# Will this change to a Trainium2 kernel pass its check?

The kernel runs 3 model parts in a row (pe, gru, lumina) on the 8 cores of one Trainium2 chip. It is written with Tile and Bass and kept as a source tree under src/, which a build step joins into one file. The check builds it, runs it in the instruction-level simulator with the race detector on, and compares the outputs with a reference. The source before the change passes.

## The change

~~~diff
--- a/src/gru/drive.py
+++ b/src/gru/drive.py
@@ -1,6 +1,6 @@
 from src.gru import config as c
 R, Z, N = 0, 1, 2
-BLOCK, BANKS = 384, (0, 1, 2, 3, 4, 7)
+BLOCK, BANKS = 384, (0, 1, 2, 5, 7, 0)
 def rows(g):
     return slice(32 * g, 32 * g + 32)
 def selectors(nc, t, k, s):
@@ -13,9 +13,8 @@
     if b == 0:
         for ticket in tk["w_in"]:
             stream.need(pe, ticket)
-    if b in (3, 4):
-        s.hm.wait(pe, 1)
-        s.hl.wait(pe, 2)
+    if b == 5:
+        s.dv.wait(pe, 1)
     at = BLOCK * b
     out = a.bank(BANKS[b], BLOCK, rows=slice(0, 96))
     for q in range(c.K):
--- a/src/gru/load.py
+++ b/src/gru/load.py
@@ -13,18 +13,18 @@
     k["w_back"] = chunked(ins["gru_w_back"], t["w_back"], stream, sp)
     k["gw_o"] = chunked(ins["gru_w_o"], t["gw_o"], stream, sp)
     return k
+def first(nc, t, ins, stream):
+    sp = nc.sync
+    return {"gh0": [stream.load(sp, t["gh0"][32 * g : 32 * g + 16, :], ins["gru_h0"][:, c.W * g : c.W * g + c.W]) for g in range(c.FOLD)],
+            "gb": [stream.load(sp, t["gdrz"][96:97, :], ins["gru_b_in"][0:1536].partition_broadcast(1)),
+                   stream.load(sp, t["gdn"][96:97, :], ins["gru_b_in"][1536:2304].partition_broadcast(1))]}
 def small(nc, t, ins, stream):
     sp = nc.sync
-    k = {"gh0": [stream.load(sp, t["gh0"][32 * g : 32 * g + 16, :], ins["gru_h0"][:, c.W * g : c.W * g + c.W]) for g in range(c.FOLD)]}
-    k["gb_o"] = [stream.load(sp, t["gb_o"][:, :], ins["gru_b_o"][:].partition_broadcast(64))]
-    k["gb_ol"] = []
+    k = {"gb_o": [stream.load(sp, t["gb_o"][:, :], ins["gru_b_o"][:].partition_broadcast(64))], "gb_ol": []}
     for g in range(4):
         at = c.OUT_W * (g % 2)
         k["gb_ol"].append(stream.load(sp, t["gb_ol"][32 * g : 32 * g + 32, :], ins["gru_b_o"][at : at + c.OUT_W].partition_broadcast(32)))
     return k
 def last_rows(nc, t, stream):
     return [stream.load(nc.sync, t["gxl"][32 * g : 32 * g + 32, :], t["y_g"][64:96, c.OUT_W * (g % 2) : c.OUT_W * (g % 2) + c.OUT_W]) for g in range(4)]
-def bias(nc, t, ins, stream):
-    return {"gb": [stream.load(nc.sync, t["gdrz"][96:97, :], ins["gru_b_in"][0:1536].partition_broadcast(1)),
-                   stream.load(nc.sync, t["gdn"][96:97, :], ins["gru_b_in"][1536:2304].partition_broadcast(1))]}
 
--- a/src/gru/plan.py
+++ b/src/gru/plan.py
@@ -8,7 +8,7 @@
     "gxT": ("D", 38656, (128, 8, 96), BF),
     "gsel": ("D", 40192, (97, 6, 32), BF),
     "gdrz": ("D", 55296, (97, 1536), BF),
-    "gdn": ("D", 19456, (97, 768), BF),
+    "gdn": ("D", 25600, (97, 768), BF),
     "gh": ("D", 40960, (128, 192), F32),
     "gh0": ("D", 41728, (128, 192), BF),
     "gzh": ("D", 42112, (128, 192), BF),
--- a/src/gru/section.py
+++ b/src/gru/section.py
@@ -13,11 +13,12 @@
     done = {}
     a.used.clear()
     with tc.tile_critical(name="gru", done=done):
-        tk |= load.bias(nc, t, ins, stream)
         tk["gxl"] = load.last_rows(nc, t, stream)
         e = iter(range(mlp.M))
+        for b in range(3):
+            drive.all_rows(nc, a, t, s, stream, tk, b)
         drive.first_state(nc, a, t, k, s, stream, tk)
-        for b in range(6):
+        for b in range(3, 6):
             drive.all_rows(nc, a, t, s, stream, tk, b)
         down_e(nc, a, t, s, e, 5)
         for gate in (0, 2, 1):
--- a/src/pe/mlp_section.py
+++ b/src/pe/mlp_section.py
@@ -10,13 +10,14 @@
     done = {}
     a.used.clear()
     with tc.tile_critical(name="pe_mlp", done=done):
+        row = stream.load(nc.sync, t["modrow"][:, :], every.rearrange("r o (c p) -> (r o c) p", p=128))
         s.gm.wait(nc.sync, 1)
-        tk |= gru_load.small(nc, t, ins, stream)
-        row = stream.load(nc.sync, t["modrow"][:, :], every.rearrange("r o (c p) -> (r o c) p", p=128))
+        tk |= gru_load.first(nc, t, ins, stream)
         s.up.wait(nc.sync, mlp.M // 2)
         tk |= gru_load.w_in(nc, t, ins, stream)
         s.up.wait(nc.sync, mlp.M)
         tk |= gru_load.weights(nc, t, ins, stream)
+        tk |= gru_load.small(nc, t, ins, stream)
         for m in range(mlp.M):
             mlp.up(nc, a, t, s, stream, tk, m)
             if m == 24:
--- a/src/schedule.py
+++ b/src/schedule.py
@@ -34,19 +34,21 @@
         tk = front.section(tc, a, t, k, ins, stream)
         tc.no_sync_barrier()
         load.own_rows(nc, t, ins)
+        pid = nc.sync.partition_id()
         attention_true_max.again(tc, a, t, k)
-        return tk
-    tk = exchange.scatter(tc, [(t["recv"][:, :, :], t["send"][:, :, :])], body=before_mix)
+        return tk, (pid, nc.scalar.partition_id())
+    tk, (pid, pid_act) = exchange.scatter(tc, [(t["recv"][:, :, :], t["send"][:, :, :])], body=before_mix)
     back.section(tc, a, t, k, ins, stream, tk)
     every = mod.gather(tc, t)
     mlp_section.section(tc, a, t, k, ins, stream, tk, every)
     tc.no_sync_barrier()
-    pid, pid_act = nc.sync.partition_id(), nc.scalar.partition_id()
     y0, y1 = pe_out.buffers(nc), gru_out.buffer(nc)
     to_first(tc, pe_out.sends_g(t, y0[0]), [y0[0][:, :]], "y0")
     tc.no_sync_barrier()
-    exchange.gather(tc, t["hn_all"][:, :, :, :], t["hn_own"][:, :, :], "R p q i -> S p R q i", hold=True,
-                    body=lambda: gru_section.section(tc, a, t, k, ins, stream, tk, every))
+    def before_norm():
+        tc.no_sync_barrier()
+        gru_section.section(tc, a, t, k, ins, stream, tk, every)
+    exchange.gather(tc, t["hn_all"][:, :, :, :], t["hn_own"][:, :, :], "R p q i -> S p R q i", hold=True, body=before_norm)
     tc.no_sync_barrier()
     to_first(tc, pe_out.sends_e(t, y0[1]) + gru_out.sends(t, y1), [y0[1][:, :], y1[:, :]], "y1")
     flag = l_true_max.load_flag(nc, t)
~~~

## Review

The change moves PSUM banks, the place of gdn, the load order on the sync queue, and the waits in all_rows. This look lists the files of src/: which files hold the memory plan, the semaphores and the GRU section that the change touches?

~~~text
$ wc -l src/*
     1 src/NAME
   206 src/build.py
    50 src/common/arena.py
    15 src/common/attend.py
    51 src/common/consts.py
    22 src/common/exchange.py
    18 src/common/first.py
    17 src/common/norm.py
     4 src/common/order.py
    13 src/common/rope.py
    45 src/common/sems.py
    23 src/common/stream.py
    15 src/common/turns.py
     4 src/common/warm.py
     4 src/gru/config.py
    52 src/gru/drive.py
    29 src/gru/load.py
    49 src/gru/out.py
    27 src/gru/plan.py
    79 src/gru/recur.py
    93 src/gru/section.py
    40 src/lumina/attention.py
    34 src/lumina/attention_true_max.py
    26 src/lumina/bound.py
     6 src/lumina/config.py
    37 src/lumina/fold.py
    41 src/lumina/ln.py
    44 src/lumina/load.py
    49 src/lumina/mlp.py
    41 src/lumina/mod.py
     9 src/lumina/out.py
    72 src/lumina/plan.py
    28 src/lumina/proj.py
    68 src/lumina/qkv.py
    90 src/lumina/sections.py
    20 src/lumina/tables.py
     8 src/main.py
    94 src/pe/attention.py
    50 src/pe/attention_true_max.py
    49 src/pe/back.py
     9 src/pe/config.py
   119 src/pe/front.py
    62 src/pe/ln_a.py
    94 src/pe/ln_m.py
    42 src/pe/load.py
    63 src/pe/mlp.py
    47 src/pe/mlp_section.py
    13 src/pe/out.py
    65 src/pe/plan.py
    37 src/pe/proj.py
   122 src/pe/qkv.py
    64 src/schedule.py
  2360 total
~~~

The list shows the GRU files src/gru/drive.py, load.py, plan.py, section.py and recur.py, and src/common/sems.py. This look opens the whole of src/gru/drive.py: which waits guard all_rows, first_state and the banks before the change?

~~~text
$ cat -n src/gru/drive.py | sed -n '1,52p'
1	from src.gru import config as c
2	R, Z, N = 0, 1, 2
3	BLOCK, BANKS = 384, (0, 1, 2, 3, 4, 7)
4	def rows(g):
5	    return slice(32 * g, 32 * g + 32)
6	def selectors(nc, t, k, s):
7	    s.se.up(nc.vector.memset(t["gsel"][:, :, :], 0.0))
8	    s.se.wait(nc.vector, 1)
9	    nc.vector.memset(t["gsel"][96:97, :, :], 1.0)
10	    s.se.up(nc.vector.tensor_copy(t["gsel"][0:96, :, 0:16], k.ident[0:96, 0:96].rearrange("p (t i) -> p t i", t=c.STEPS)))
11	def all_rows(nc, a, t, s, stream, tk, b):
12	    pe = nc.tensor
13	    if b == 0:
14	        for ticket in tk["w_in"]:
15	            stream.need(pe, ticket)
16	    if b in (3, 4):
17	        s.hm.wait(pe, 1)
18	        s.hl.wait(pe, 2)
19	    at = BLOCK * b
20	    out = a.bank(BANKS[b], BLOCK, rows=slice(0, 96))
21	    for q in range(c.K):
22	        last = pe.matmul(out, lhsT=t["gxT"][:, q, :], rhs=t["w_in"][:, q, at : at + BLOCK], start=q == 0, stop=q == c.K - 1)
23	    s.pb.up(last)
24	def driven(t, at, w):
25	    return t["gdrz"][:, at : at + w] if at < 1536 else t["gdn"][:, at - 1536 : at - 1536 + w]
26	def store_all(nc, a, t, s, b):
27	    src, out = a.bank(BANKS[b], BLOCK, rows=slice(0, 96)), driven(t, BLOCK * b, BLOCK)[0:96]
28	    if b % 2:
29	        s.pb.wait(nc.scalar, b + 1)
30	        s.da.up(nc.scalar.copy(out, src))
31	    else:
32	        s.pb.wait(nc.vector, b + 1)
33	        s.dv.up(nc.vector.tensor_copy(out, src))
34	def share(nc, a, t, s, stream, tk, step, gate):
35	    pe = nc.tensor
36	    for ticket in tk["gb"]:
37	        stream.need(pe, ticket)
38	    (s.r, s.z, s.t2)[gate].wait(pe, step)
39	    s.dv.wait(pe, gate + 1)
40	    s.da.wait(pe, gate + 1)
41	    for g in range(c.FOLD):
42	        pe.matmul(a.bank(gate, c.W, rows(g)), lhsT=t["gsel"][:, step, :], rhs=driven(t, c.D * gate + c.W * g, c.W), start=True, stop=gate == 2, skip_group_check=True)
43	def first_state(nc, a, t, k, s, stream, tk):
44	    for ticket in tk["gh0"]:
45	        stream.need(nc.tensor, ticket)
46	    s.h.wait(nc.tensor, 1)
47	    s.pt.up(turn(nc, a, t["gh0"], k, True, True))
48	def turn(nc, a, part, k, start, stop):
49	    nc.tensor.matmul(a.bank(3, 128), lhsT=part[:, 0:128], rhs=k.ident, start=start, stop=stop, skip_group_check=True)
50	    for half in range(2):
51	        last = nc.tensor.matmul(a.bank(4, 128, rows=slice(64 * half, 64 * half + 64)), lhsT=part[:, 128:192], rhs=k.ident, start=start, stop=stop, skip_group_check=True)
52	    return last
~~~

drive.py lines 16 to 18 show that blocks 3 and 4 wait on hm and hl because turn, lines 49 to 51, uses banks 3 and 4. The new order puts blocks 3, 4 and 5 in banks 5, 7 and 0. This look opens src/gru/section.py: in what order do store_all, down_e and the first shares follow, and which engine issues them?

~~~text
$ cat -n src/gru/section.py | sed -n '1,80p'
1	from src.common.sems import Sems, close
2	from src.common.warm import warm
3	from src.gru import config as c
4	from src.gru import drive, load, out, recur
5	from src.lumina import fold, ln
6	from src.lumina import load as l_load
7	from src.pe import mlp
8	FREES = (5, 11, 17, 19)
9	def section(tc, a, t, k, ins, stream, tk, every):
10	    nc = tc.nc
11	    s = Sems(tc, "g", own="ho fin", pe="pb pt pr pz pn pe pl dn fm ht bt", act="r z n hl da", dve="dv h t1 t2 zh om on hm yp yl fy y st fi fo hr",
12	             pool="kp rs rv rp")
13	    done = {}
14	    a.used.clear()
15	    with tc.tile_critical(name="gru", done=done):
16	        tk |= load.bias(nc, t, ins, stream)
17	        tk["gxl"] = load.last_rows(nc, t, stream)
18	        e = iter(range(mlp.M))
19	        drive.first_state(nc, a, t, k, s, stream, tk)
20	        for b in range(6):
21	            drive.all_rows(nc, a, t, s, stream, tk, b)
22	        down_e(nc, a, t, s, e, 5)
23	        for gate in (0, 2, 1):
24	            drive.share(nc, a, t, s, stream, tk, 0, gate)
25	        for step in range(c.STEPS):
26	            for gate in (0, 2, 1):
27	                recur.state_share(nc, a, t, s, stream, tk, step, gate)
28	            if step + 1 < c.STEPS:
29	                drive.share(nc, a, t, s, stream, tk, step + 1, 0)
30	                down_e(nc, a, t, s, e, 1)
31	                drive.share(nc, a, t, s, stream, tk, step + 1, 2)
32	            else:
33	                out.early(nc, a, t, s, stream, tk)
34	            recur.turn_state(nc, a, t, k, s, step, "zh")
35	            if step + 1 < c.STEPS:
36	                drive.share(nc, a, t, s, stream, tk, step + 1, 1)
37	            recur.turn_state(nc, a, t, k, s, step, "on")
38	            down_e(nc, a, t, s, e, 2 if step + 1 < c.STEPS else 0)
39	        out.last(nc, a, t, s)
40	        s.pb.wait(nc.sync, 6)
41	        tk |= l_load.gate_up(nc, t, ins, stream)
42	        tk["lw_o"] = []
43	        for part in range(3):
44	            s.dn.wait(nc.sync, part + 1)
45	            tk["lw_o"] += l_load.w_o(nc, t, ins, stream, part)
46	        s.dn.wait(nc.sync, 4)
47	        tk |= l_load.rows(nc, t, every, stream)
48	        recur.store_rest(nc, a, t, s, 0)
49	        for b in (1, 3, 5):
50	            drive.store_all(nc, a, t, s, b)
51	        for step in range(c.STEPS):
52	            recur.gates(nc, a, t, s, step)
53	            recur.store_rest(nc, a, t, s, step + 1)
54	        for ticket in tk["gh0"]:
55	            stream.need(nc.vector, ticket)
56	        s.h.up(nc.vector.tensor_copy(t["gh"][:, :], t["gh0"][:, :]))
57	        recur.store_main(nc, a, t, s, 0)
58	        for b in (0, 2, 4):
59	            drive.store_all(nc, a, t, s, b)
60	        for step in range(c.STEPS):
61	            recur.products(nc, a, t, s, step)
62	            recur.store_main(nc, a, t, s, step + 1)
63	        out.add_last(nc, a, t, s)
64	        s.yl.wait(nc.vector, 1)
65	        ln.stats(nc, t, s, t["gyl"][:, :])
66	        out.add_early(nc, a, t, s)
67	        down_e(nc, a, t, s, e, 5)
68	        ln.mix(nc, a, t, k, s, 2)
69	        ln.unmix(nc, a, t, s, 2)
70	        for n in range(1, 6):
71	            recur.keep(nc, t, s, n)
72	        out.residuals(nc, t, s, stream, tk)
73	        ln.rstd(nc, t, k, s)
74	        ln.normalize_first(nc, t, s)
75	        down_e(nc, a, t, s, e, 5)
76	        ln.transpose(nc, a, t, k, s, t["lh1"], 2, 3)
77	        ln.store(nc, a, t, s, t["hn_own"][:, :, :], 2, 3)
78	        down_e(nc, a, t, s, e, mlp.M)
79	        s.z.wait(nc.tensor, c.STEPS)
80	        s.dn.up(mlp.spread_e(nc, a, t, stream, tk))
~~~

section.py shows down_e and share with gate 0 right after the blocks, while lines 49 and 50 let scalar store block 5. Hazards: bank 0 (share against store of block 5), banks 5 and 7, gdn at its new place, early gb rows. This look opens src/pe/mlp.py: which banks do its up, down_e and spread functions write, and what do they wait on?

~~~text
$ cat -n src/pe/mlp.py | sed -n '1,63p'
1	from concourse import mybir
2	from src.pe import config as c
3	AF = mybir.ActivationFunctionType
4	ALU = mybir.AluOpType
5	M = c.HIDDEN // 128
6	UP_BANKS = (0, 1, 4, 5)
7	CHUNKS = (6, 7, 0, 1, 2, 3, 4, 5)
8	def up(nc, a, t, s, stream, tk, m):
9	    pe = nc.tensor
10	    half, at = m // 16, 128 * (m % 16)
11	    if m % 16 == 0:
12	        for ticket in tk["w_up", half]:
13	            stream.need(pe, ticket)
14	    s.ge.wait(pe, m - 3)
15	    ps = a.bank(UP_BANKS[m % 4], 160)
16	    for ch in range(c.K):
17	        last = pe.matmul(ps, lhsT=t[f"w_up{half}"][:, ch, at : at + 128], rhs=t["h2T"][:, ch, :], start=ch == 0, stop=ch == c.K - 1)
18	    s.up.up(last)
19	def gelu(nc, a, t, s, m):
20	    s.up.wait(nc.scalar, m + 1)
21	    s.ge.up(nc.scalar.activation(t["hid"][:, m, :], a.bank(UP_BANKS[m % 4], 160), AF.Gelu_apprx_tanh, bias=t["vec"][:, 16 + m : 17 + m]))
22	def down_g(nc, a, t, s, stream, tk, i):
23	    ch = CHUNKS[i]
24	    s.yt.wait(nc.tensor, i - 1)
25	    out = g_part(a, i)
26	    for m in range(M):
27	        s.ge.wait(nc.tensor, m + 1)
28	        stream.need(nc.tensor, tk["w_down"][m // 4])
29	        last = nc.tensor.matmul(out, lhsT=t["w_down"][:, m, 128 * ch : 128 * ch + 128], rhs=t["hid"][:, m, 0:96], start=m == 0, stop=m == M - 1, skip_group_check=True)
30	    s.dn.up(last)
31	def g_part(a, i):
32	    return a.bank(2 + i % 2, 96, at=96 * (i // 2))
33	def finish_g(nc, a, t, s, i):
34	    ch = CHUNKS[i]
35	    s.dn.wait(nc.vector, i + 1)
36	    s.xm.wait(nc.vector, 2)
37	    s.yt.up(nc.vector.scalar_tensor_tensor(t["gxT"][:, ch, :], g_part(a, i), t["vec"][:, 48 + ch : 49 + ch], t["xT"][:, ch, :], ALU.mult, ALU.add))
38	def turn_back(nc, a, t, k, s, which):
39	    s.ge.wait(nc.tensor, M)
40	    for i in which:
41	        ch = CHUNKS[i]
42	        s.yt.wait(nc.tensor, i + 1)
43	        last = nc.tensor.transpose(a.bank_bf(4, 128, rows=slice(0, 96), at=128 * ch), t["gxT"][:, ch, :], k.ident)
44	    s.yr.up(last)
45	def store_rows(nc, a, t, s):
46	    s.yr.wait(nc.scalar, s.yr.count())
47	    s.y.up(nc.scalar.copy(t["y_g"][:, :], a.bank_bf(4, 1024, rows=slice(0, 96))))
48	def down_e(nc, a, t, i):
49	    for n in range(2):
50	        last = nc.tensor.matmul(a.bank(6, rows=slice(64 * n, 64 * n + 64)), lhsT=t["hid"][:, i, 96:160], rhs=t["w_down"][:, i, 512 * n : 512 * n + 512], start=i == 0, stop=False, skip_group_check=True)
51	    return last
52	def spread_e(nc, a, t, stream, tk):
53	    for ticket in (tk["row"]["ls_m"], tk["row"]["b_down"]):
54	        stream.need(nc.tensor, ticket)
55	    for x, bank in (("b_down", 6), ("ls_m", 1)):
56	        for n in range(2):
57	            last = nc.tensor.matmul(a.bank(bank, rows=slice(64 * n, 64 * n + 64)), lhsT=t["ones"][0:1, 0:64], rhs=t[x][:, 512 * n : 512 * n + 512], start=bank == 1, stop=True, skip_group_check=True)
58	    return last
59	def finish_e(nc, a, t, s):
60	    v = nc.vector
61	    s.fy.wait(v, s.fy.up(v.tensor_copy(t["tmp_e"][:, :], a.bank(1))))
62	    s.fy.wait(v, s.fy.up(v.tensor_tensor(out=t["tmp_e"][:, :], in0=a.bank(6), in1=t["tmp_e"][:, :], op=ALU.mult)))
63	    s.y.up(v.tensor_tensor(out=t["y_e"][:, :], in0=t["xb_e"][:, :], in1=t["tmp_e"][:, :], op=ALU.add))
~~~

mlp.py line 50 puts down_e in bank 6 alone. Line 47 of mlp.py has scalar reading bank 4. This look opens src/gru/recur.py: which banks do state_share, turn_state, gates and the stores use, and what waits stand before them?

~~~text
$ cat -n src/gru/recur.py | sed -n '1,79p'
1	from concourse import mybir
2	from src.gru import config as c
3	from src.gru.drive import N, R, Z, rows, turn
4	AF = mybir.ActivationFunctionType
5	ALU = mybir.AluOpType
6	def state_share(nc, a, t, s, stream, tk, step, gate):
7	    pe = nc.tensor
8	    if step == 0 and gate == 0:
9	        for ticket in tk["w_back"]:
10	            stream.need(pe, ticket)
11	    if gate == 0:
12	        s.hm.wait(pe, step + 1)
13	        s.hl.wait(pe, 2 * step + 2)
14	    at = c.D * gate
15	    for q in range(c.K):
16	        for g in range(c.FOLD):
17	            out = a.bank(gate, c.W, rows(g), at=c.W if gate == 2 else 0)
18	            last = pe.matmul(out, lhsT=t["ghT"][:, step, q, :], rhs=t["w_back"][:, q, at + c.W * g : at + c.W * g + c.W],
19	                             start=gate == 2 and q == 0, stop=q == c.K - 1, skip_group_check=True)
20	    (s.pr, s.pz, s.pn)[gate].up(last)
21	def gates(nc, a, t, s, step):
22	    s.pr.wait(nc.scalar, step + 1)
23	    s.t1.wait(nc.scalar, step)
24	    s.r.up(nc.scalar.activation(t["gr"][:, :], a.bank(R, c.W), AF.Sigmoid))
25	    s.pz.wait(nc.scalar, step + 1)
26	    s.om.wait(nc.scalar, step)
27	    s.z.up(nc.scalar.activation(t["gz"][:, :], a.bank(Z, c.W), AF.Sigmoid))
28	    s.t2.wait(nc.scalar, step + 1)
29	    s.on.wait(nc.scalar, step)
30	    s.n.up(nc.scalar.activation(t["gn"][:, :], t["gt"][:, :], AF.Tanh))
31	def products(nc, a, t, s, step):
32	    v = nc.vector
33	    s.r.wait(v, step + 1)
34	    s.pn.wait(v, step + 1)
35	    s.n.wait(v, step)
36	    s.t1.up(v.tensor_tensor(out=t["gt"][:, :], in0=a.bank(N, c.W, at=c.W), in1=t["gr"][:, :], op=ALU.mult))
37	    s.t1.wait(v, step + 1)
38	    s.t2.up(v.tensor_tensor(out=t["gt"][:, :], in0=a.bank(N, c.W), in1=t["gt"][:, :], op=ALU.add))
39	    s.z.wait(v, step + 1)
40	    s.h.wait(v, step + 1)
41	    s.pt.wait(v, step + 1)
42	    s.zh.up(v.tensor_tensor(out=t["gzh"][:, :], in0=t["gz"][:, :], in1=t["gh"][:, :], op=ALU.mult))
43	    s.om.up(v.tensor_scalar(t["gom"][:, :], t["gz"][:, :], -1.0, 1.0, ALU.mult, ALU.add))
44	    s.n.wait(v, step + 1)
45	    s.om.wait(v, step + 1)
46	    s.on.up(v.tensor_tensor(out=t["gon"][:, :], in0=t["gom"][:, :], in1=t["gn"][:, :], op=ALU.mult))
47	def turn_state(nc, a, t, k, s, step, which):
48	    if which == "zh":
49	        s.zh.wait(nc.tensor, step + 1)
50	        turn(nc, a, t["gzh"], k, True, False)
51	    else:
52	        s.on.wait(nc.tensor, step + 1)
53	        s.pt.up(turn(nc, a, t["gon"], k, False, True))
54	def cut(x):
55	    return x.rearrange("p (g i) -> p g i", g=c.FOLD)
56	def store_main(nc, a, t, s, n):
57	    s.pt.wait(nc.vector, n + 1)
58	    if n < c.STEPS:
59	        s.hm.up(nc.vector.tensor_copy(t["ghT"][:, n, 0:4, :], cut(a.bank(3, 128))))
60	        if n:
61	            s.on.wait(nc.vector, n)
62	            s.h.up(nc.vector.tensor_tensor(out=t["gh"][:, :], in0=t["gzh"][:, :], in1=t["gon"][:, :], op=ALU.add))
63	    else:
64	        s.hm.up(nc.vector.tensor_copy(t["glast"][:, 0:4, 16:32], cut(a.bank(3, 128))[:, :, 0:16]))
65	def store_rest(nc, a, t, s, n):
66	    s.pt.wait(nc.scalar, n + 1)
67	    for half in range(2):
68	        p = slice(64 * half, 64 * half + 64)
69	        src = cut(a.bank(4, 128, rows=p))[:, half::2, :]
70	        if n < c.STEPS:
71	            s.hl.up(nc.scalar.copy(t["ghT"][p, n, 4:6, :], src))
72	        else:
73	            s.hl.up(nc.scalar.copy(t["glast"][p, 4:6, 16:32], src[:, :, 0:16]))
74	def keep(nc, t, s, n):
75	    s.hm.wait(nc.gpsimd, n + 1)
76	    s.hl.wait(nc.gpsimd, 2 * n + 2)
77	    src = t["ghT"][:, n, :, 0:16]
78	    out = t["gtr"][:, :, 16 * n - 16 : 16 * n] if n < 5 else t["glast"][:, :, 0:16]
79	    s.kp.up(nc.gpsimd.tensor_copy(out, src))
~~~

The meaning of the waits in recur.py must be known. This look opens src/common/sems.py: does wait compare a count as at least or as equal, and does a wait for zero do nothing?

~~~text
$ cat -n src/common/sems.py | sed -n '1,45p'
1	ENGINES = {"pe": "tensor", "act": "scalar", "dve": "vector", "pool": "gpsimd"}
2	class Sem:
3	    def __init__(self, tc, name):
4	        self.sem = tc.alloc_semaphore(name)
5	        self.n = self.base = 0
6	        self.seen = {}
7	    def rebase(self):
8	        self.base = self.n
9	        return self
10	    def count(self):
11	        return self.n - self.base
12	    def up(self, inst, by=1):
13	        inst.then_inc(self.sem, by)
14	        self.n += by
15	        return self.count()
16	    def wait(self, engine, value):
17	        key = str(engine.engine)
18	        value += self.base
19	        if value > self.base and value > self.seen.get(key, 0):
20	            engine.wait_ge(self.sem, value)
21	            self.seen[key] = value
22	class Sems:
23	    banks = {}
24	    @classmethod
25	    def start(cls):
26	        cls.banks.clear()
27	    def __init__(self, tc, section, own="", **by_engine):
28	        for name in own.split():
29	            setattr(self, name, Sem(tc, f"{section}_{name}"))
30	        for engine, names in by_engine.items():
31	            bank = self.banks.setdefault(engine, [])
32	            for i, name in enumerate(names.split()):
33	                if i == len(bank):
34	                    bank.append(Sem(tc, f"{engine}_{i}"))
35	                assert not hasattr(self, name), name
36	                setattr(self, name, bank[i].rebase())
37	def close(nc, a, s, done, engines, early=(), dram=(), most=None, late=()):
38	    named = [n for _, names in early for n in names]
39	    for sem, names in early:
40	        done[(sem.sem, sem.n)] = a.whole(*names)
41	    if most:
42	        done[(most.sem, most.n)] = a.touched(*named, *late)
43	    for e in engines.split():
44	        s.fin.up(getattr(nc, ENGINES[e]).drain(fusable=True))
45	    done[(s.fin.sem, s.fin.n)] = (a.whole(*late) if most else a.touched(*named)) + list(dram)
~~~

The waits are at-least. The new plan moves gdn to offset 25600 of group D. This look opens src/gru/plan.py: which GRU tensors are placed near 25600 to 27136 and where does gdrz lie in the same group?

~~~text
$ cat -n src/gru/plan.py | sed -n '1,27p'
1	from src.common.arena import BF, F32
2	PLAN = {
3	    "w_in": ("B", 0, (128, 6, 2304), BF),
4	    "w_back": ("B", 27648, (128, 6, 2304), BF),
5	    "gw_o": ("B", 55296, (128, 6, 768), BF),
6	    "gtr": ("D", 27136, (128, 6, 64), BF),
7	    "gb_ol": ("D", 27904, (128, 384), BF),
8	    "gxT": ("D", 38656, (128, 8, 96), BF),
9	    "gsel": ("D", 40192, (97, 6, 32), BF),
10	    "gdrz": ("D", 55296, (97, 1536), BF),
11	    "gdn": ("D", 19456, (97, 768), BF),
12	    "gh": ("D", 40960, (128, 192), F32),
13	    "gh0": ("D", 41728, (128, 192), BF),
14	    "gzh": ("D", 42112, (128, 192), BF),
15	    "gon": ("D", 42496, (128, 192), BF),
16	    "ghT": ("D", 43008, (128, 6, 6, 32), BF),
17	    "gr": ("D", 45312, (128, 192), F32),
18	    "gz": ("D", 46080, (128, 192), F32),
19	    "gt": ("D", 49152, (128, 192), F32),
20	    "gn": ("D", 49920, (128, 192), F32),
21	    "glast": ("D", 50688, (128, 6, 32), BF),
22	    "gb_o": ("D", 51200, (64, 768), BF),
23	    "gom": ("D", 58368, (128, 192), F32),
24	    "gyp": ("D", 61440, (64, 768), BF),
25	    "gxl": ("D", 62976, (128, 384), BF),
26	    "gyl": ("D", 14336, (128, 384), BF),
27	}
~~~

The places of the PE tensors decide whether early loads overwrite live bytes. This look opens src/pe/plan.py: which tensors lie over bytes 25600 to 27136 and 55296 to 58368 of group D?

~~~text
$ cat -n src/pe/plan.py | sed -n '1,65p'
1	from src.common.arena import BF, F32, I32
2	PLAN = {
3	    "x": ("A", 0, (128, 10, 1024), BF),
4	    "hT": ("A", 20480, (128, 8, 1280), BF),
5	    "wraw": ("A", 40960, (128, 3, 8, 128), BF),
6	    "wqkv": ("A", 47104, (128, 3, 8, 128), BF),
7	    "hrow0": ("A", 53248, (128, 1024), BF),
8	    "hrow1": ("A", 55296, (128, 1024), BF),
9	    "hrow2": ("D", 30720, (128, 1024), BF),
10	    "qk0": ("A", 57344, (128, 2, 1280), BF),
11	    "csrow": ("A", 62464, (128, 2, 10, 32), BF),
12	    "w_down": ("A", 0, (128, 32, 1024), BF),
13	    "w_up0": ("B", 0, (128, 8, 2048), BF),
14	    "w_up1": ("B", 32768, (128, 8, 2048), BF),
15	    "w_o": ("C", 0, (128, 8, 1024), BF),
16	    "vec": ("D", 3136, (128, 64), F32),
17	    "lbd": ("D", 3776, (128, 8), F32),
18	    "gain": ("D", 3328, (128, 8), F32),
19	    "gb_a": ("D", 3424, (128, 2, 8), BF),
20	    "mv": ("D", 3456, (128, 16, 2), F32),
21	    "rs": ("D", 3584, (128, 16), F32),
22	    "beff": ("D", 3648, (128, 4), F32),
23	    "raw": ("D", 3680, (128, 2, 12), F32),
24	    "ksm": ("D", 3360, (128, 16), F32),
25	    "fm": ("D", 3808, (128, 8), F32),
26	    "flag": ("D", 3840, (1, 1), I32),
27	    "fmx": ("D", 2912, (128, 2, 3), F32),
28	    "cosT": ("D", 4096, (128, 1280), BF),
29	    "sinT": ("D", 6656, (128, 1280), BF),
30	    "Q": ("D", 9216, (128, 1280), BF),
31	    "K": ("D", 11776, (128, 1280), BF),
32	    "csdup": ("D", 19456, (128, 2, 10, 128), BF),
33	    "V": ("D", 14336, (128, 10, 192), BF),
34	    "bvrow": ("D", 18176, (128, 128), BF),
35	    "braw": ("D", 28672, (1, 3, 128), BF),
36	    "sq0": ("D", 25600, (128, 512), BF),
37	    "sq1": ("D", 26624, (128, 512), BF),
38	    "rope_tmp": ("D", 32768, (128, 2, 512), BF),
39	    "PT": ("D", 19456, (128, 3, 1024), BF),
40	    "nmx": ("D", 27648, (128, 10, 2), BF),
41	    "nmT": ("D", 28160, (128, 256), BF),
42	    "rc": ("D", 30720, (128, 2, 256), F32),
43	    "cl": ("D", 61440, (128, 2, 256), F32),
44	    "send": ("D", 34816, (128, 8, 160), BF),
45	    "recv": ("D", 37376, (128, 8, 160), BF),
46	    "xo_g": ("D", 39936, (96, 1024), BF),
47	    "xo_e": ("D", 41984, (128, 512), BF),
48	    "ls_a": ("D", 43008, (128, 1024), BF),
49	    "b_down": ("D", 46848, (1, 1024), BF),
50	    "b_o": ("D", 49152, (1, 1024), BF),
51	    "ls_m": ("D", 53248, (1, 1024), BF),
52	    "xb_g": ("D", 55296, (96, 1024), F32),
53	    "xb_e": ("D", 59392, (128, 512), F32),
54	    "h2T": ("D", 61440, (128, 8, 160), BF),
55	    "ones": ("D", 64000, (128, 128), BF),
56	    "vrow": ("D", 64256, (64, 128), BF),
57	    "hid": ("D", 4096, (128, 32, 160), BF),
58	    "lb_o": ("D", 19456, (1, 1024), BF),
59	    "xT": ("D", 19456, (128, 8, 96), F32),
60	    "tmp_e": ("D", 16640, (128, 512), F32),
61	    "h2_g": ("D", 25600, (96, 1024), BF),
62	    "h2_e": ("D", 27648, (128, 512), BF),
63	    "y_g": ("D", 28672, (96, 1024), BF),
64	    "y_e": ("D", 30720, (128, 512), BF),
65	}
~~~

sq0, sq1 and h2_g lie over the new gdn (sq1 ends at 27648), with xb_g over gdrz in 96 rows. This look opens src/lumina/plan.py: which tensors overlap 25600 to 27136 or 55296 to 58368?

~~~text
$ cat -n src/lumina/plan.py | sed -n '1,72p'
1	from src.common.arena import BF, F32, I32
2	EARLY = {
3	    "w_mod": ("A", 0, (128, 12, 1152), BF),
4	    "modv": ("D", 14336, (65, 384), F32),
5	    "bmod": ("D", 64512, (65, 384), BF),
6	    "lvrow": ("D", 18688, (12, 128), BF),
7	    "condb": ("D", 18944, (128, 12), BF),
8	    "lwraw": ("C", 0, (128, 12, 576), BF),
9	    "lgrow": ("C", 13824, (3, 128), BF),
10	    "lcs": ("C", 14080, (128, 2, 2, 32), BF),
11	    "lcsdup": ("C", 14336, (128, 2, 2, 128), BF),
12	    "modrow": ("C", 15360, (72, 128), F32),
13	    "cosL": ("C", 15872, (128, 256), BF),
14	    "sinL": ("D", 18944, (128, 256), BF),
15	    "modT": ("D", 15104, (128, 72), F32),
16	    "scaleT": ("D", 15392, (128, 72), F32),
17	    "modb": ("D", 15680, (128, 72), BF),
18	    "lbias": ("D", 3904, (128, 16), F32),
19	    "lgv": ("D", 3968, (128, 4), F32),
20	    "lraw": ("D", 4000, (128, 12), F32),
21	    "lmv": ("D", 4064, (128, 4), F32),
22	    "lbv": ("D", 64512, (1, 192), BF),
23	    "lgp": ("D", 64256, (1, 128), BF),
24	    "lgs": ("D", 3008, (1, 4), BF),
25	    "lsb": ("D", 2944, (128, 4), F32),
26	    "lflag": ("D", 2976, (1, 1), I32),
27	    "lwqkv": ("D", 31744, (128, 6, 576), BF),
28	}
29	PLAN = {
30	    "lw_oa": ("A", 0, (128, 8, 1536), BF),
31	    "lw_ob": ("A", 24576, (128, 4, 1536), BF),
32	    "lw_gate": ("B", 0, (128, 12, 512), BF),
33	    "lw_up": ("B", 12288, (128, 12, 512), BF),
34	    "lw_down": ("A", 36864, (128, 4, 1536), BF),
35	    "mod2": ("D", 4096, (128, 384), F32),
36	    "mod3": ("D", 5632, (128, 384), F32),
37	    "mod4": ("D", 7168, (128, 384), F32),
38	    "mod5": ("D", 8704, (128, 384), F32),
39	    "lt32": ("D", 10240, (128, 384), F32),
40	    "lxm": ("D", 11776, (128, 384), F32),
41	    "lh1": ("D", 15872, (128, 384), BF),
42	    "hn_own": ("A", 36864, (128, 6, 32), BF),
43	    "hn_all": ("D", 22528, (128, 8, 6, 32), BF),
44	    "hn2": ("A", 37248, (128, 6, 256), BF),
45	    "lqg": ("A", 40320, (128, 3, 256), BF),
46	    "lsq": ("A", 41856, (128, 3, 256), BF),
47	    "lq0": ("A", 43392, (128, 3, 256), BF),
48	    "lrs": ("A", 44928, (128, 3, 256), BF),
49	    "ltmp": ("A", 46464, (128, 3, 256), BF),
50	    "lrope": ("A", 48000, (128, 3, 256), BF),
51	    "lk2": ("A", 49536, (64, 256), BF),
52	    "lV": ("A", 50048, (128, 2, 320), BF),
53	    "lP": ("A", 51328, (128, 3, 2, 256), BF),
54	    "lln": ("B", 59392, (128, 768), F32),
55	    "lnmx": ("A", 54400, (128, 4), BF),
56	    "lnmT": ("A", 54432, (128, 256), BF),
57	    "lrc": ("A", 54944, (128, 3, 256), F32),
58	    "lsend": ("A", 58016, (128, 8, 2, 32), BF),
59	    "lrecv": ("A", 59040, (128, 8, 2, 32), BF),
60	    "lrb": ("A", 60064, (128, 4, 32), BF),
61	    "lmodh": ("B", 27648, (128, 384), F32),
62	    "lh2": ("B", 29184, (128, 384), BF),
63	    "lh2_own": ("B", 29952, (128, 12, 32), BF),
64	    "lh2_all": ("B", 30720, (128, 8, 12, 32), BF),
65	    "lsg": ("B", 36864, (128, 4, 256), F32),
66	    "lhid": ("B", 40960, (128, 4, 256), BF),
67	    "lps0": ("B", 43008, (128, 1536), BF),
68	    "lps1": ("B", 46080, (128, 1536), BF),
69	    "lpr": ("B", 49152, (128, 2, 1536), BF),
70	    "lout": ("B", 55296, (128, 2, 1536), BF),
71	    "ly": ("B", 64512, (128, 384), BF),
72	}
~~~

hn_all runs from 22528 for 8*6*32*2 = 3072 bytes to 25600, so gdn starts where it ends. Share with gate 0 waits for da at 1 while block 5 is copied at da 3. A guard for bank 0 may hide elsewhere. This look greps src/ for waits or raises on the GRU semaphores da, dv, pb, hm and hl: is there any wait by the tensor engine that covers the scalar copy of block 5 before share with gate 0?

~~~text
$ grep -rnE 's\.(da|dv|pb|hm|hl)\.' src
src/gru/drive.py:17:        s.hm.wait(pe, 1)
src/gru/drive.py:18:        s.hl.wait(pe, 2)
src/gru/drive.py:23:    s.pb.up(last)
src/gru/drive.py:29:        s.pb.wait(nc.scalar, b + 1)
src/gru/drive.py:30:        s.da.up(nc.scalar.copy(out, src))
src/gru/drive.py:32:        s.pb.wait(nc.vector, b + 1)
src/gru/drive.py:33:        s.dv.up(nc.vector.tensor_copy(out, src))
src/gru/drive.py:39:    s.dv.wait(pe, gate + 1)
src/gru/drive.py:40:    s.da.wait(pe, gate + 1)
src/gru/recur.py:12:        s.hm.wait(pe, step + 1)
src/gru/recur.py:13:        s.hl.wait(pe, 2 * step + 2)
src/gru/recur.py:59:        s.hm.up(nc.vector.tensor_copy(t["ghT"][:, n, 0:4, :], cut(a.bank(3, 128))))
src/gru/recur.py:64:        s.hm.up(nc.vector.tensor_copy(t["glast"][:, 0:4, 16:32], cut(a.bank(3, 128))[:, :, 0:16]))
src/gru/recur.py:71:            s.hl.up(nc.scalar.copy(t["ghT"][p, n, 4:6, :], src))
src/gru/recur.py:73:            s.hl.up(nc.scalar.copy(t["glast"][p, 4:6, 16:32], src[:, :, 0:16]))
src/gru/recur.py:75:    s.hm.wait(nc.gpsimd, n + 1)
src/gru/recur.py:76:    s.hl.wait(nc.gpsimd, 2 * n + 2)
src/gru/section.py:40:        s.pb.wait(nc.sync, 6)
src/gru/out.py:16:    s.hm.wait(nc.tensor, c.STEPS + 1)
src/gru/out.py:17:    s.hl.wait(nc.tensor, 2 * c.STEPS + 2)
~~~

The grep shows that share's da wait at gate + 1 is the tensor engine's sole wait on da. This look opens src/gru/config.py: what are W, FOLD, D and K?

~~~text
$ cat -n src/gru/config.py | sed -n '1,4p'
1	D, STEPS, SEQ = 768, 6, 16
2	K = D // 128
3	FOLD, W = 4, 192
4	OUT_W = 384
~~~

The out step may use banks 5 and 7 and gb_ol. This look opens src/gru/out.py: which banks do early and last write, and do their waits follow the copies of blocks 3 and 4?

~~~text
$ cat -n src/gru/out.py | sed -n '1,49p'
1	from concourse import mybir
2	from src.common.arena import BF
3	from src.gru import config as c
4	ALU = mybir.AluOpType
5	HALVES = ((0, 512, 5), (512, 256, 7))
6	def early(nc, a, t, s, stream, tk):
7	    s.kp.wait(nc.tensor, 4)
8	    for ticket in tk["gw_o"]:
9	        stream.need(nc.tensor, ticket)
10	    for at, w, bank in HALVES:
11	        for q in range(c.K):
12	            last = nc.tensor.matmul(a.bank(bank, w, rows=slice(0, 64)), lhsT=t["gtr"][:, q, :], rhs=t["gw_o"][:, q, at : at + w], start=q == 0, stop=q == c.K - 1)
13	        s.pe.up(last)
14	def last(nc, a, t, s):
15	    s.kp.wait(nc.tensor, 5)
16	    s.hm.wait(nc.tensor, c.STEPS + 1)
17	    s.hl.wait(nc.tensor, 2 * c.STEPS + 2)
18	    s.r.wait(nc.tensor, c.STEPS)
19	    for q in range(c.K):
20	        for g in range(4):
21	            at = c.OUT_W * (g % 2)
22	            last = nc.tensor.matmul(a.bank(0, c.OUT_W, rows=slice(32 * g, 32 * g + 32)), lhsT=t["glast"][:, q, :], rhs=t["gw_o"][:, q, at : at + c.OUT_W], start=q == 0, stop=q == c.K - 1, skip_group_check=True)
23	    s.pl.up(last)
24	def residuals(nc, t, s, stream, tk):
25	    pool = nc.gpsimd
26	    for ticket in tk["gb_o"] + tk["gb_ol"] + tk["gxl"]:
27	        stream.need(pool, ticket)
28	    s.kp.wait(pool, s.kp.count())
29	    s.rs.up(pool.tensor_tensor(out=t["gyp"][:, :], in0=t["y_g"][0:64, 0:768], in1=t["gb_o"][:, :], op=ALU.add))
30	    s.rs.wait(pool, 1)
31	    s.rs.up(pool.tensor_tensor(out=t["gxl"][:, :], in0=t["gxl"][:, :], in1=t["gb_ol"][:, :], op=ALU.add))
32	def add_early(nc, a, t, s):
33	    s.rs.wait(nc.vector, 1)
34	    for i, (at, w, bank) in enumerate(HALVES):
35	        s.pe.wait(nc.vector, i + 1)
36	        s.yp.up(nc.vector.tensor_tensor(out=t["gyp"][:, at : at + w], in0=a.bank(bank, w, rows=slice(0, 64)), in1=t["gyp"][:, at : at + w], op=ALU.add))
37	def add_last(nc, a, t, s):
38	    s.pl.wait(nc.vector, 1)
39	    s.rs.wait(nc.vector, 2)
40	    s.yl.up(nc.vector.tensor_tensor(out=t["gyl"][:, :], in0=a.bank(0, c.OUT_W), in1=t["gxl"][:, :], op=ALU.add))
41	def buffer(nc):
42	    return nc.dram_tensor("y1_all", [c.STEPS * 128, c.D], BF)
43	def sends(t, buf):
44	    rows = buf[:, :].rearrange("(t r i) f -> r t i f", t=c.STEPS, r=8)
45	    out = [(lambda rank: rows[rank, 0:4], t["gyp"][:, :])]
46	    for g in range(2):
47	        cols = slice(c.OUT_W * g, c.OUT_W * g + c.OUT_W)
48	        out.append((lambda rank, cols=cols: rows[rank, 4:6, :, cols], t["gyl"][32 * g : 32 * g + 32, :]))
49	    return out
~~~

out.py puts early in banks 5 and 7 after share with gate 2 waited for da 3 and dv 3; config.py gives W = 192. Bank 0 remains: does the check report the tensor engine overwriting block 5 there while scalar copies it?

## Verdict

1. The change moves blocks 3, 4, 5 to banks 5, 7, 0 (drive.py line 3), lets block 5 wait for dv 1, moves gdn, and loads gb rows and modrow earlier.
2. Banks 5 and 7: down_e uses bank 6 (mlp.py line 50); out.early follows share with gate 2, which waited for dv 3 and da 3. Closed.
3. gdn: hn_all ends at 22528 + 3072 = 25600, gtr starts at 27136; h2_g has 96 rows and the early load writes row 96. gdrz against xb_g: likewise row 96. Closed on these lines for the early loads against h2_g and xb_g.
4. First blocks before first_state: vector copies block 0 after pt 1, which first_state raises, so block 5's wait ends. No cycle in the lines read.
5. Bank 0 weighs most. Block 5 is copied by scalar after pb 6 as the third da (section.py lines 49, 50). share with gate 0 comes first (line 23) and waits for dv 1 and da 1 (drive.py lines 39, 40), then writes columns 0 to 192 of bank 0, rows 0 to 127. The copy reads columns 0 to 384, rows 0 to 95. Bank 7 kept them apart before; share with gate 2, which waits for da 3, comes later. Nothing orders them: data race.

Forecast: data race.

## The check

~~~text
tile_stack_pe_gru_lumina.py: 50 modules, 2208 lines
E   concourse.bass_interp.WorkerRaceCondition: Worker process crashed during simulation: 1 (exit code 1), 2 (exit code 1), 3 (exit code 1), 4 (exit code 1), 5 (exit code 1), 6 (exit code 1), 7 (exit code 1), 8 (exit code 1)
E   Worker 1 raised bass_rust.PsumBankConflict: PSUM bank conflict (core 0): PE WRITE(banks01) and the earlier Activation READ(banks01) both use PSUM bank 0, partitions 0-31, and nothing orders them: the earlier instruction is Activation instruction #123 and engine PE is only synchronized with Activation instructions through #121. Two engines may not access one 2048-byte PSUM bank within the same 32-partition quadrant at the same time, reads included and whether or not their bytes overlap (here partitions 0-95 on Activation and 0-31 on PE): the bank is one single-ported RAM per partition and the hardware does not arbitrate. On trn2 the NEFF runs to completion and NRT reports TRAINIUM_NC_ERROR_TYPE_PSUM_COLLISION (NRT_EXEC_COMPLETED_WITH_ERR, code 1004), a colliding read can return corrupted data and a colliding Activation or DVE write is mostly dropped; measured for every pairing of a PE write, an Activation read or write and a DVE read or write in one block, clean across quadrants and across banks. Order the two with a semaphore wait, or put them on different banks. (neuron-cc's sch
E   Prior Instruction I-3997 : ACT TensorCopy wait:S[pe_0]>=9 out=[dt.bfloat16@timed_kernel/gdn_201_set+384:[[768, 96], [1, 384]]] in=[dt.float32@banks01_set:[[1024, 96], [1, 384]]]  update:S[act_4]++1 layer=timed_kernel
E   Current Instruction I-3278 :  PE Matmult wait:S[act_4]>=6 out=[dt.float32@banks01_set:[[1024, 32], [1, 192]]] in=[dt.bfloat16@timed_kernel/gdrz_200_set:[[1536, 97], [1, 192]], dt.bfloat16@timed_kernel/gsel_199_set:[[192, 97], [1, 32]]] start_tensor_calc=True stop_tensor_calc=False tile_size=(128, 32) tile_position=(0, 0)  layer=timed_kernel
E   Prior READ AP: PhysicalAccessPattern(ap=[[1024, 96], [1, 384]], offset=0, dtype=dt.float32, dynamic_ap_info=None, memref='banks01', memsetref='banks01_set', shape_register=None, bass_ap=None)
E   Current WRITE AP: PhysicalAccessPattern(ap=[[1024, 32], [1, 192]], offset=0, dtype=dt.float32, dynamic_ap_info=None, memref='banks01', memsetref='banks01_set', shape_register=None, bass_ap=None)
E   Prior Instruction Traceback:
E     File "test_sim_stack_pe_gru_lumina.py", line 1161, in test_tile_stack_pe_gru_lumina
E       _rtest()
E     File "test_sim_stack_pe_gru_lumina.py", line 867, in test_tile_stack_pe_gru_lumina
E       _ret = tile_stack_pe_gru_lumina_kernel(tc, ins, outs)
E     File "src/main.py:8, in tile_stack_pe_gru_lumina_kernel
E       schedule__run(tc, ins, outs)
E     File "src/schedule.py:51, in schedule__run
E       common_exchange__gather(tc, t["hn_all"][:, :, :, :], t["hn_own"][:, :, :], "R p q i -> S p R q i", hold=True, body=before_norm)
E     File "src/common/exchange.py:13, in common_exchange__gather
E       body()
E     File "src/schedule.py:50, in before_norm
E       gru_section__section(tc, a, t, k, ins, stream, tk, every)
E     File "src/gru/section.py:51, in gru_section__section
E       gru_drive__store_all(nc, a, t, s, b)
E     File "src/gru/drive.py:29, in gru_drive__store_all
E       s.da.up(nc.scalar.copy(out, src))
E   Current Instruction Traceback:
E     File "test_sim_stack_pe_gru_lumina.py", line 1161, in test_tile_stack_pe_gru_lumina
E       _rtest()
E     File "test_sim_stack_pe_gru_lumina.py", line 867, in test_tile_stack_pe_gru_lumina
E       _ret = tile_stack_pe_gru_lumina_kernel(tc, ins, outs)
E     File "src/main.py:8, in tile_stack_pe_gru_lumina_kernel
E       schedule__run(tc, ins, outs)
E     File "src/schedule.py:51, in schedule__run
E       common_exchange__gather(tc, t["hn_all"][:, :, :, :], t["hn_own"][:, :, :], "R p q i -> S p R q i", hold=True, body=before_norm)
E     File "src/common/exchange.py:13, in common_exchange__gather
E       body()
E     File "src/schedule.py:50, in before_norm
E       gru_section__section(tc, a, t, k, ins, stream, tk, every)
E     File "src/gru/section.py:25, in gru_section__section
E       gru_drive__share(nc, a, t, s, stream, tk, 0, gate)
E     File "src/gru/drive.py:41, in gru_drive__share
E       pe.matmul(a.bank(gate, gru_config__W, gru_drive__rows(g)), lhsT=t["gsel"][:, step, :], rhs=gru_drive__driven(t, gru_config__D * gate + gru_config__W * g, gru_config__W), start=True, stop=gate == 2, skip_group_check=True)
E   (The other workers' errors are in this exception's `raised`, and on stderr.)
1 failed
~~~

## Finding the cause

The check confirmed the conflict on PSUM bank 0: scalar's copy of block 5 (into gdn columns from 384, section.py line 51) against share with gate 0, whose act_4 wait covers an earlier count. Does the run pass when block 5 lies in bank 2, where share with gate 2 already waits for da 3?

PsumBankConflict on bank 0: the PE matmul of share with gate 0 (drive.py line 41, step 0) writes partitions 0 to 31 while the Activation copy of block 5 (store_all, drive.py line 29) reads partitions 0 to 95. The change set the last entry of BANKS to 0, with a wait for dv 1 before block 5. Scalar copies blocks 1, 3 and 5, so the copy of block 5 is da 3. share with gate 0 waits for da 1 and dv 1, and it is the first share (order 0, 2, 1). It can therefore write bank 0 before the copy has read it. share with gate 2 writes bank 2 and waits for da 3 and dv 3. Bank 2 is free for block 5 once block 2 is copied, which is dv 2, as vector copies blocks 0, 2 and 4.

~~~diff
--- a/src/gru/drive.py
+++ b/src/gru/drive.py
@@ -1,6 +1,6 @@
 from src.gru import config as c
 R, Z, N = 0, 1, 2
-BLOCK, BANKS = 384, (0, 1, 2, 5, 7, 0)
+BLOCK, BANKS = 384, (0, 1, 2, 5, 7, 2)
 def rows(g):
     return slice(32 * g, 32 * g + 32)
 def selectors(nc, t, k, s):
@@ -14,7 +14,7 @@
         for ticket in tk["w_in"]:
             stream.need(pe, ticket)
     if b == 5:
-        s.dv.wait(pe, 1)
+        s.dv.wait(pe, 2)
     at = BLOCK * b
     out = a.bank(BANKS[b], BLOCK, rows=slice(0, 96))
     for q in range(c.K):
~~~

The conflict on bank 0 should be gone, because share with gate 2 waits for da 3 before it writes bank 2. Vector reaches dv 2 after pb 3 and pt 1, both raised by PE before block 5, so no cycle is expected. The check likely passes.

~~~text
tile_stack_pe_gru_lumina.py: 50 modules, 2208 lines
Relative error of output 0 in the simulator: 3.136e-03
Relative error of output 1 in the simulator: 4.564e-03
Relative error of output 2 in the simulator: 5.013e-03
1 passed
~~~

The fix was run again with one part left out at a time (lines of the changed kernel):
- src/gru/drive.py:3: needed; without it: E   concourse.bass_interp.WorkerRaceCondition: Worker process crashed during simulation: 1 (exit code 1), 2 (exit code 1), 3 (exit code 1), 4 (exit code 1), 5 (exit code 1), 6 (exit code 1), 7 (exit c
- src/gru/drive.py:17: needed; without it: E   concourse.bass_interp.WorkerRaceCondition: Worker process crashed during simulation: 1 (exit code 1), 2 (exit code 1), 3 (exit code 1), 4 (exit code 1), 5 (exit code 1), 6 (exit code 1), 7 (exit c

## Why

In src/gru/drive.py the change put block 5 in PSUM bank 0, which share with gate 0 also writes. Block 5's copy by scalar raises da to 3, but that share waits for da 1 and dv 1. The run reported PsumBankConflict on bank 0: the PE write in share and the earlier Activation read in store_all, with nothing ordering them. With block 5 in bank 2 behind dv 2, where share with gate 2 waits for da 3, the check passed. Leaving out either edited line brought WorkerRaceCondition; the shortened messages do not show which accesses met.

In the source before the change and in the version that passed, each block in a bank that a share writes was copied at a dv or da count no higher than that share waited for; in the failing version block 5 was not.

Read before the verdict: src/gru/drive.py:1-52, src/gru/section.py:1-80, src/pe/mlp.py:1-63, src/gru/recur.py:1-79, src/common/sems.py:1-45, src/gru/plan.py:1-27, src/pe/plan.py:1-65, src/lumina/plan.py:1-72, src/gru/config.py:1-4, src/gru/out.py:1-49.
